# Will this change to a Trainium2 kernel pass its check?

The kernel runs 3 model parts in a row (internlm, longf, tinymoe) on the 8 cores of one Trainium2 chip. It is written with Tile and Bass and kept as a source tree under src/, which a build step joins into one file. The check builds it, runs it in the instruction-level simulator with the race detector on, and compares the outputs with a reference. The source before the change passes.

## The change

~~~diff
--- a/src/common/arena.py
+++ b/src/common/arena.py
@@ -10,13 +10,13 @@
 assert C + 3 * PIECE <= 229344
 SLOTS = [zone + n * PIECE for zone in (A, B, C) for n in range(3)]
 BANKS = {
-    0: "x transposed (chunks 0..7); internlm output, blocks 0..2 and 6, 7; y0 of tile 0 turned back; longf output and down; expert sum",
-    1: "x transposed (chunks 8..15); q/k transposed of tiles 3, 4; weights of unit 9; internlm output, blocks 3..5; y0 turned back; longf down; expert sum",
-    2: "q/k/v, even tiles; scores of unit 9; longf k of tiles 2, 0; weights of odd longf units; longf up; expert sum",
-    3: "q/k/v, odd tiles; scores of unit 9; longf q/v of tiles 2, 0; mix of odd longf units; longf up; gate, even",
-    4: "q/k transposed of tiles 0..2, weights of a unit transposed; x1 transposed; up, even",
-    5: "scores, even units (unit 8 takes 5 and 6); longf k of tile 1; longf up; gate, odd",
-    6: "scores, odd units; longf q/v of tile 1; norms; longf down; up, odd",
+    0: "x transposed (chunks 0..7); internlm output, blocks 0..2; scores of longf unit 12; longf output and down; expert sum",
+    1: "x transposed (chunks 8..15); q/k transposed of tiles 3, 4; weights of unit 9; scores of longf unit 13; internlm output, blocks 3..7; longf down; expert sum",
+    2: "q/k/v, even tiles; scores of unit 9; longf k of tile 1; weights of odd longf units; longf up; y0 turned back; expert sum",
+    3: "q/k/v, odd tiles; scores of unit 9; longf q/v of tile 1; mix of odd longf units; longf up; y0 of tile 0 turned back; gate, even",
+    4: "q/k transposed of tiles 0..2, weights of a unit transposed; x1 transposed; norms; up, even",
+    5: "scores, even units (unit 8 takes 5 and 6); longf k of tile 0; longf up; gate, odd",
+    6: "scores, odd units; longf q/v of tile 0; longf down; up, odd",
     7: "mix of a unit; gates of the expert layer; longf down; selected rows",
 }
 class Places:
--- a/src/common/stream.py
+++ b/src/common/stream.py
@@ -1,11 +1,11 @@
 RING, BIG, PARTS = 16, 4, 3
 def semaphores(tc):
     return [tc.alloc_semaphore(f"ring{n}") for n in range(RING)], [tc.alloc_semaphore(f"big{n}") for n in range(BIG)]
-def small(queue, ring, first, loads):
+def small(nc, ring, first, loads):
     for j, (dst, src) in enumerate(loads, first):
         if j >= RING:
-            queue.wait_ge(ring[j % RING], 16 * (j // RING))
-        queue.dma_start(dst, src).then_inc(ring[j % RING], 16)
+            nc.sync.wait_ge(ring[j % RING], 16 * (j // RING))
+        nc.sync.dma_start(dst, src).then_inc(ring[j % RING], 16)
 def large(nc, big, first, loads):
     for j, (parts, credits) in enumerate(loads, first):
         assert len(parts) == PARTS
--- a/src/internlm/config.py
+++ b/src/internlm/config.py
@@ -8,7 +8,7 @@
 OWN = FIRST + 128
 RANGES = ((0, 384), (768, 640))
 BLOCKS = 8
-STEPS = ((0, 3, 0), (3, 6, 1), (6, 8, 0))
+STEPS = ((0, 3, 0), (3, 6, 1), (6, 8, 1))
 LOAD_X = (0, 1, 9, 12, 13)
 LOAD_GAIN = 2
 LOAD_W = (5, 8)
--- a/src/internlm/deliver.py
+++ b/src/internlm/deliver.py
@@ -14,14 +14,15 @@
 def pe(k):
     pe, t, s = k.nc.tensor, k.t, k.s
     pe.wait_ge(s.ys, 4)
-    for src, bank, n in ((t.yT, 1, 128), (t.yT0, 0, FIRST)):
+    pe.wait_ge(s.ge, 2)
+    for src, bank, n in ((t.yT, 2, 128), (t.yT0, 3, FIRST)):
         for b in range(BLOCKS):
             last = pe.transpose(k.bank16[bank][0:n, 128 * b : 128 * b + 128], src[:, b], t.ident)
         last.then_inc(s.nt, 1)
 def act(k):
     a, t, s = k.nc.scalar, k.t, k.s
     a.wait_ge(s.x1s, 8 * GROUP * (8 + 2 * 4))
-    for n, (dst, bank, rows) in enumerate(((t.yn, 1, 128), (t.yn0, 0, FIRST))):
+    for n, (dst, bank, rows) in enumerate(((t.yn, 2, 128), (t.yn0, 3, FIRST))):
         a.wait_ge(s.nt, n + 1)
         src = k.bank16[bank][0:rows]
         a.copy(dst[:, 0:384].rearrange("t (q b) -> t b q", b=3), src[:, 0:384].rearrange("t (b q) -> t b q", b=3))
--- a/src/internlm/output.py
+++ b/src/internlm/output.py
@@ -4,7 +4,7 @@
 def blocks(k, n):
     lo, hi, bank = STEPS[n]
     return k.bank[bank][:, 0 : OWN * (hi - lo)].rearrange("p (b t) -> p b t", t=OWN)
-def pe(k, n):
+def begin_pe(k, n):
     pe, t, s, y, (lo, hi, _) = k.nc.tensor, k.t, k.s, blocks(k, n), STEPS[n]
     if n == 0:
         for j in range(LOAD_XO - 3, LOAD_XO + 1):
@@ -13,9 +13,9 @@
             pe.wait_ge(k.big[j % BIG], 16 * PARTS * (j // BIG + 1))
         pe.wait_ge(s.xe, 2 * TILES)
     elif n == 1:
-        pe.wait_ge(s.te, UNITS)
+        pe.wait_ge(s.ex, UNITS + 6)
     else:
-        pe.wait_ge(s.ys, 2)
+        pe.wait_ge(s.ys, 3)
     for b in range(lo, hi):
         pe.matmul(y[:, b - lo, 0:FIRST], block(t.xo0, b), t.ident[0:FIRST, 0:FIRST], start=b == lo, stop=False, skip_group_check=True)
     for b in range(lo, hi):
@@ -23,10 +23,12 @@
     if n == 0:
         pe.wait_ge(s.x1r0, EIGHT * CORES * GROUP)
         pe.wait_ge(s.x1r1, EIGHT * CORES * GROUP)
-    for b in range(lo, hi):
-        for c in range(CHUNKS):
-            last = pe.matmul(y[:, b - lo], block(t.wo[:, c], b), t.mixT[:, c // 2, c % 2], start=False, stop=c == CHUNKS - 1, skip_group_check=True)
-    last.then_inc(s.oo, 1)
+def block_pe(k, n, b):
+    pe, t, y, (lo, hi, _) = k.nc.tensor, k.t, blocks(k, n), STEPS[n]
+    for c in range(CHUNKS):
+        last = pe.matmul(y[:, b - lo], block(t.wo[:, c], b), t.mixT[:, c // 2, c % 2], start=False, stop=c == CHUNKS - 1, skip_group_check=True)
+    if b == hi - 1:
+        last.then_inc(k.s.oo, 1)
 def dve(k, n):
     dve, t, y, (lo, hi, _) = k.nc.vector, k.t, blocks(k, n), STEPS[n]
     dve.wait_ge(k.s.oo, n + 1)
--- a/src/internlm/plan.py
+++ b/src/internlm/plan.py
@@ -2,7 +2,7 @@
 from src.common.arena import A, B, R1, R4
 from src.common.routes import IDS, rank
 from src.common.types import BF, F32
-from src.internlm.config import BIG_O, CHUNKS, FIRST, LOAD_GAIN, LOAD_X, LOAD_XO, TILES, columns_of, tile_of
+from src.internlm.config import BIG_O, CHUNKS, FIRST, LOAD_XO, TILES, columns_of, tile_of
 PLACES = {
     "gain": (R1, (128, 16), BF), "cs": (R1 + 32, (128, 2, 5, 64), BF), "ssq": (R1 + 1312, (128, 8), F32), "rms": (R1 + 1344, (128, 8), F32),
     "lnv": (R1 + 1376, (128, 8), F32), "stat": (R1 + 1408, (128, 16, 4), F32), "rot": (R1 + 1664, (128, 2, 4, 3, 64), F32),
@@ -25,9 +25,7 @@
     by_tile = lambda n: ins["internlm_" + n].rearrange("(i p) e -> p i e", p=128)
     gain = (t.gain, ins["internlm_g_a"].rearrange("(p c) -> p c", c=CHUNKS))
     turn = [(t.cs[:, 0], by_tile("cos")), (t.cs[:, 1], by_tile("sin"))]
-    stream.small(nc.sync, k.ring, 0, [*x[0:2], gain])
-    stream.small(nc.scalar, k.ring, LOAD_GAIN + 1, w)
-    stream.small(nc.sync, k.ring, LOAD_X[2], [x[2], *turn, *x[3:5]])
+    stream.small(nc, k.ring, 0, [*x[0:2], gain, *w, x[2], *turn, *x[3:5]])
     for j in range(LOAD_XO - 3, LOAD_XO + 1):
         nc.sync.wait_ge(k.ring[j % stream.RING], 16 * (j // stream.RING))
     for arm in nc.sync.switch_core_id(n=IDS):
--- a/src/longf/attend.py
+++ b/src/longf/attend.py
@@ -12,7 +12,7 @@
     if u == FIRST_UNIT:
         free = [(k.s.ld, 2), (k.s.la, 2), (k.s.con, RANKED)]
     else:
-        free = {2: [(k.s.nv, 2)], 4: [(k.s.ex, u - 3)], 5: [(k.s.ex, u - 3)]}.get(u - FIRST_UNIT, [])
+        free = {2: [(k.s.ys, 2)], 3: [(k.s.te, FIRST_UNIT)], 4: [(k.s.ex, u - 3)], 5: [(k.s.ex, u - 3)]}.get(u - FIRST_UNIT, [])
     if u == FIRST_UNIT + HEADS:
         free = [*free, (k.s.x2h, EIGHT * 3)]
     rows, b = slice(64 * (h % 2), 64 * (h % 2) + 64), h // 2
--- a/src/longf/config.py
+++ b/src/longf/config.py
@@ -12,5 +12,5 @@
 LOCAL_TOKEN = (0, 64, 128, 192, 128, 192, 0, 64)
 LOAD_QKV, LOAD_BQK, LOAD_BV, LOAD_BO, LOAD_VEC, LOAD_BUP, LOAD_BDOWN = (BEFORE + n for n in (2, 6, 7, 8, 16, 17, 18))
 LOADS = 19
-BIG_O, BIG_UP, BIG_DOWN = 4, 5, 7
+BIG_O, BIG_UP, BIG_DOWN = 4, 6, 8
 
--- a/src/longf/mlp.py
+++ b/src/longf/mlp.py
@@ -49,6 +49,7 @@
     if q == 0:
         if tile == 0:
             pe.wait_ge(s.xf, 1)
+            pe.wait_ge(s.ys, 4)
             pe.wait_ge(s.gp, 3)
             pe.wait_ge(k.ring[LOAD_BDOWN % RING], 16 * (LOAD_BDOWN // RING + 1))
             pe.wait_ge(k.big[BIG_DOWN % BIG], 16 * PARTS * (BIG_DOWN // BIG + 1))
--- a/src/longf/plan.py
+++ b/src/longf/plan.py
@@ -21,7 +21,7 @@
 def load_heads(k):
     by_chunk = lambda n: k.ins["longf_" + n].rearrange("(h p c) n -> p h c n", h=2, c=3)
     loads = [(dst.rearrange("p (h c) n -> p h c n", h=2), by_chunk(n)) for dst, n in ((k.t.wq2, "w_q"), (k.t.wk2, "w_k"), (k.t.wv2, "w_v"))]
-    stream.small(k.nc.sync, k.ring, BEFORE, loads)
+    stream.small(k.nc, k.ring, BEFORE, loads)
 def load_small(k):
     t, ins = k.t, k.ins
     column = lambda n, lo, hi: ins["longf_" + n][lo:hi].unsqueeze(1)
@@ -34,7 +34,7 @@
     for j, n in enumerate(("g_a", "b_a", "g_m", "b_m")):
         loads += [(t.vec[64 * h : 64 * h + 64, j], row(n, HALF * h, HALF * h + HALF).to_broadcast([64, HALF])) for h in range(2)]
     loads += [(t.rows[0:1, 0:768], row("b_up", 0, 768)), (t.rows[32:33, 0:768], row("b_down", 0, 768))]
-    stream.small(k.nc.sync, k.ring, LOAD_QKV + 1, loads)
+    stream.small(k.nc, k.ring, LOAD_QKV + 1, loads)
 def load_big(k, j, dst, name, credits):
     src = k.ins["longf_" + name].rearrange("(c p) n -> p c n", p=128)
     stream.large(k.nc, k.big, j, [([(dst[:, c : c + 2], src[:, c : c + 2]) for c in (0, 2, 4)], credits)])
@@ -43,5 +43,5 @@
 def load_up(k):
     load_big(k, BIG_UP, k.t.wu, "w_up", [(k.s.lk, 2), (k.s.lq, 2)])
 def load_down(k):
-    load_big(k, BIG_DOWN, k.t.wd, "w_down", [])
+    load_big(k, BIG_DOWN, k.t.wd, "w_down", [(k.s.lo, 1)])
 
--- a/src/schedule.py
+++ b/src/schedule.py
@@ -14,6 +14,7 @@
     lplan.load_output(k)
     lplan.load_small(k)
     mplan.load_small(k)
+    mplan.load_pieces(k, 0, 1)
 def attention_pe(k):
     turn.pe(k, 0)
     turn.pe(k, 1)
@@ -53,9 +54,9 @@
     attend.turn_pe(k, 9)
     attend.mix_pe(k, 8)
     attend.mix_pe(k, 9)
-    for n in range(3):
-        output.pe(k, n)
-    deliver.pe(k)
+    output.begin_pe(k, 0)
+    for b in range(3):
+        output.block_pe(k, 0, b)
 def attention_act(k):
     k.nc.scalar.preload_act_table_set("natural_log_exp_and_others")
     norm.act(k, 0)
@@ -84,7 +85,6 @@
     attend.exp_act(k, 9)
     attend.turned_act(k, 8)
     attend.turned_act(k, 9)
-    deliver.act(k)
 def attention_dve(k):
     for i in range(2):
         for b in range(2):
@@ -122,8 +122,7 @@
     attend.mixed_dve(k, 8)
     attend.mixed_dve(k, 9)
     deliver.clear_dve(k)
-    for n in range(3):
-        output.dve(k, n)
+    output.dve(k, 0)
 def attention_pool(k):
     consts.pool(k)
     project.sums(k, 0, k.nc.gpsimd)
@@ -138,7 +137,6 @@
     deliver.credit_pool(k)
     handover.pool(k)
     gather.sent_pool(k)
-UNITS = range(10, 16)
 def longf_pe(k):
     warm.pe(k, 20, 6)
     for n in range(2):
@@ -181,32 +179,72 @@
     scatter.pool(k)
 def longf_sp(k):
     lplan.load_up(k)
-    mplan.load_pieces(k, 0, 1)
+    mplan.load_pieces(k, 1, 2)
+def longf_pe(k):
+    warm.pe(k, 14, 6)
+    for n in range(2):
+        lproject.pe(k, n)
+    for u in (10, 11, 12):
+        lattend.scores_pe(k, u)
+    lattend.turn_pe(k, 10)
+    lattend.turn_pe(k, 11)
+    lattend.mix_pe(k, 10)
+    lattend.scores_pe(k, 13)
+    lattend.turn_pe(k, 12)
+    lattend.mix_pe(k, 11)
+    lattend.scores_pe(k, 14)
+    lattend.scores_pe(k, 15)
+    lattend.mix_pe(k, 12)
+    lattend.turn_pe(k, 13)
+    for u in (14, 15):
+        lattend.turn_pe(k, u)
+        lattend.mix_pe(k, u - 1)
+    lattend.mix_pe(k, 15)
+def longf_act(k):
+    for n in range(2):
+        lproject.act(k, n)
+    for step, u in zip("xxtxttxxtxtt", (10, 11, 10, 12, 11, 12, 13, 14, 13, 15, 14, 15)):
+        (lattend.exp_act if step == "x" else lattend.turned_act)(k, u)
+def longf_dve(k):
+    lproject.bias_dve(k)
+    for n in range(2):
+        lproject.dve(k, n)
+    steps = {"m": lattend.max_dve, "w": lattend.weigh_dve, "o": lattend.mixed_dve}
+    for step, u in zip("mmwmwowommwomwowoo", (10, 11, 10, 12, 11, 10, 12, 11, 13, 14, 13, 12, 15, 14, 13, 15, 14, 15)):
+        steps[step](k, u)
+def longf_pool(k):
+    handover.sent_pool(k)
+    handover.halo_pool(k)
+    scatter.pool(k)
+def mlp_sp(k):
     lplan.load_down(k)
-    mplan.load_pieces(k, 1, 6)
-def mlp_sp(k):
-    mplan.load_pieces(k, 6, 9)
+    mplan.load_pieces(k, 2, 5)
 def mlp_pe(k):
     gates.pe(k)
-    warm.pe(k, 8, 6)
+    output.begin_pe(k, 1)
+    for b in (3, 4, 5):
+        output.block_pe(k, 1, b)
     loutput.pe(k)
-    warm.pe(k, 6, 6)
+    output.begin_pe(k, 2)
+    output.block_pe(k, 2, 6)
     loutput.pair_pe(k)
-    warm.pe(k, 6, 6)
+    output.block_pe(k, 2, 7)
+    warm.pe(k, 3, 6)
     mlp.turn_pe(k)
-    warm.pe(k, 12, 6)
+    warm.pe(k, 14, 6)
     for q in range(3):
         mlp.up_pe(k, q)
     for tile in range(2):
         for q in range(3):
             mlp.down_pe(k, tile, q)
-    warm.pe(k, 24, 5)
+    deliver.pe(k)
+    warm.pe(k, 16, 5)
     finish.pe(k)
     warm.pe(k, 8, 5)
     enter.pair_pe(k)
     warm.pe(k, 3, 5)
     enter.pick_pe(k)
-    warm.pe(k, 12, 5)
+    warm.pe(k, 14, 5)
 def mlp_act(k):
     loutput.act(k)
     k.nc.scalar.preload_act_table_set("gelu_apprx_tanh_and_others")
@@ -214,14 +252,17 @@
         mlp.gelu_act(k, q)
     k.nc.scalar.preload_act_table_set("natural_log_exp_and_others")
     parts.copy_act(k)
+    deliver.act(k)
     finish.act(k)
     enter.squares_act(k)
     enter.rms_act(k)
 def mlp_dve(k):
     gates.diagonal_dve(k)
     gates.dve(k)
+    output.dve(k, 1)
     loutput.dve(k)
     mlp.turned_dve(k)
+    output.dve(k, 2)
     loutput.rest_dve(k)
     parts.copy_dve(k)
     parts.add_dve(k)
@@ -234,7 +275,7 @@
     parts.pool(k, 1)
     enter.pool(k)
 def experts_sp(k):
-    mplan.load_pieces(k, 9, 15)
+    mplan.load_pieces(k, 5, 15)
 def experts_pe(k):
     for e in range(5):
         experts.pe(k, "gate", e)
@@ -254,6 +295,7 @@
     reduce.copy_dve(k, 2)
     reduce.add_dve(k)
 def experts_pool(k):
+    deliver.pool(k)
     finish.clear_pool(k)
     finish.pool(k)
     reduce.clear_pool(k)
--- a/src/tinymoe/config.py
+++ b/src/tinymoe/config.py
@@ -10,5 +10,5 @@
 LOAD_GATES, LOAD_GAIN = FIRST + BEFORE, FIRST + BEFORE + 1
 PIECES = [("gate", 0), ("up", 0), ("gate", 1), ("up", 1), ("down", 0), ("gate", 2), ("up", 2), ("down", 1),
           ("gate", 3), ("up", 3), ("down", 2), ("gate", 4), ("up", 4), ("down", 3), ("down", 4)]
-BIG_PIECES = (6, *range(8, 22))
+BIG_PIECES = (5, 7, *range(9, 22))
 
--- a/src/tinymoe/down.py
+++ b/src/tinymoe/down.py
@@ -9,6 +9,7 @@
         y = k.bank[b][0:TOKENS]
         if e == 0 and b == 0:
             pe.wait_ge(s.dc, 1)
+            pe.wait_ge(s.nv, 2)
         for f in range(BLOCKS):
             last = pe.matmul(y, t.hid3[:, e % 2, f], getattr(t, f"piece{j}")[:, f, 512 * b : 512 * b + 512], start=e == 0 and f == 0, stop=False, skip_group_check=True)
         if e == EXPERTS - 1:
--- a/src/tinymoe/experts.py
+++ b/src/tinymoe/experts.py
@@ -10,6 +10,7 @@
     if j == 0:
         pe.wait_ge(s.x5r, EIGHT * SOURCES)
         pe.wait_ge(s.ge, 3)
+        pe.wait_ge(s.nv, 2)
     if e >= 2:
         pe.wait_ge(s.sl if kind == "gate" else s.hd, e - 1)
     pe.wait_ge(k.big[BIG_PIECES[j] % BIG], 16 * PARTS * (BIG_PIECES[j] // BIG + 1))
--- a/src/tinymoe/plan.py
+++ b/src/tinymoe/plan.py
@@ -1,7 +1,9 @@
 from src.common import stream
 from src.common.arena import R1, R2, R4, SLOTS
+from src.common.routes import EIGHT
 from src.common.types import BF, F32
-from src.tinymoe.config import BIG_PIECES, CHUNKS, LOAD_GATES, PIECES, WIDTH
+from src.internlm.config import TILES
+from src.tinymoe.config import BIG_PIECES, CHUNKS, LOAD_GATES, PIECES, SOURCES, WIDTH
 PLACES = {
     "h": (R1 + 41600, (128, 3, 12, 32), BF), "y2": (R2 + 28288, (96, 1536), BF), "part": (R2 + 3712, (96, 1536), F32),
     "sg": (R2 + 19072, (128, 2, 4, 96), F32), "hid3": (R2 + 12928, (128, 2, 4, 96), BF), "s1": (R2 + 35200, (96, 4, 192), F32),
@@ -13,18 +15,23 @@
 LOCAL = "gp gq rq xs hp hw mg mu sl sb hd dw yy pd pa su zy2".split()
 REMOTE = ["x5r", "x6r", "x7r"]
 SENT = ["x5s", "x6s", "x7s"]
-EARLY = 9
+EARLY = 5
 def room(k, j):
     s = k.s
-    if j < 3:
+    if j == 0:
+        return [(s.tx, 2 * TILES), (s.sq, 3 * TILES), (s.acc, TILES)]
+    if j == 1:
         return [(s.lk, 2), (s.lq, 2)]
-    if j < 6:
-        return [(s.oo, 3)]
+    if j < 4:
+        return [(s.oo, 3), (s.up, 1)]
+    if j == 4:
+        return [(s.zz, 1)]
+    entered = [(s.x5r, EIGHT * SOURCES)]
     if j < 9:
-        return [(s.lo, 1), (s.up, 3), (s.dn, 2)]
+        return [(s.lo, 1), (s.up, 3), (s.dn, 2), *entered]
     return [(s.mg, 1), (s.mu, 1), (s.mg, 2), (s.mu, 2), (s.dw, 1), (s.mg, 3)][j - 9 : j - 8]
 def load_small(k):
-    stream.small(k.nc.sync, k.ring, LOAD_GATES, [(k.t.gt, k.ins["tinymoe_gates"][:]), (k.t.gm, k.ins["tinymoe_g_m"].rearrange("(p c) -> p c", c=CHUNKS))])
+    stream.small(k.nc, k.ring, LOAD_GATES, [(k.t.gt, k.ins["tinymoe_gates"][:]), (k.t.gm, k.ins["tinymoe_g_m"].rearrange("(p c) -> p c", c=CHUNKS))])
 def load_pieces(k, lo, hi):
     for j in range(lo, hi):
         kind, e = PIECES[j]
~~~

## Review

The diff moves the internlm output blocks 3 to 7, deliver.pe and deliver.act out of the attention phase in src/schedule.py, and defines longf_pe a second time. Which calls stand ahead and behind on each engine in the old schedule from line 119 on, including the place of deliver.pool and the order in which the phases are run?

~~~text
$ cat -n src/schedule.py | sed -n '119,198p'
119	    attend.mixed_dve(k, 7)
120	    attend.weigh_dve(k, 8)
121	    attend.weigh_dve(k, 9)
122	    attend.mixed_dve(k, 8)
123	    attend.mixed_dve(k, 9)
124	    deliver.clear_dve(k)
125	    for n in range(3):
126	        output.dve(k, n)
127	def attention_pool(k):
128	    consts.pool(k)
129	    project.sums(k, 0, k.nc.gpsimd)
130	    project.sums(k, 1, k.nc.gpsimd)
131	    gather.pool(k, 0)
132	    project.sums(k, 2, k.nc.gpsimd)
133	    gather.pool(k, 1)
134	    project.sums(k, 3, k.nc.gpsimd)
135	    gather.pool(k, 2)
136	    gather.pool(k, 3)
137	    gather.pool(k, 4)
138	    deliver.credit_pool(k)
139	    handover.pool(k)
140	    gather.sent_pool(k)
141	UNITS = range(10, 16)
142	def longf_pe(k):
143	    warm.pe(k, 20, 6)
144	    for n in range(2):
145	        lproject.pe(k, n)
146	    for u in range(10, 14):
147	        lattend.scores_pe(k, u)
148	    for u in UNITS:
149	        lattend.turn_pe(k, u)
150	        if u > 10:
151	            lattend.mix_pe(k, u - 1)
152	        if u + 4 in UNITS:
153	            lattend.scores_pe(k, u + 4)
154	    lattend.mix_pe(k, 15)
155	def longf_act(k):
156	    for n in range(2):
157	        lproject.act(k, n)
158	    lattend.exp_act(k, 10)
159	    lattend.exp_act(k, 11)
160	    for u in UNITS:
161	        if u + 2 in UNITS:
162	            lattend.exp_act(k, u + 2)
163	        lattend.turned_act(k, u)
164	def longf_dve(k):
165	    lproject.bias_dve(k)
166	    for n in range(2):
167	        lproject.dve(k, n)
168	    lattend.max_dve(k, 10)
169	    lattend.max_dve(k, 11)
170	    for u in UNITS:
171	        lattend.weigh_dve(k, u)
172	        if u + 2 in UNITS:
173	            lattend.max_dve(k, u + 2)
174	        if u > 10:
175	            lattend.mixed_dve(k, u - 1)
176	    lattend.mixed_dve(k, 15)
177	def longf_pool(k):
178	    handover.sent_pool(k)
179	    handover.halo_pool(k)
180	    deliver.pool(k)
181	    scatter.pool(k)
182	def longf_sp(k):
183	    lplan.load_up(k)
184	    mplan.load_pieces(k, 0, 1)
185	    lplan.load_down(k)
186	    mplan.load_pieces(k, 1, 6)
187	def mlp_sp(k):
188	    mplan.load_pieces(k, 6, 9)
189	def mlp_pe(k):
190	    gates.pe(k)
191	    warm.pe(k, 8, 6)
192	    loutput.pe(k)
193	    warm.pe(k, 6, 6)
194	    loutput.pair_pe(k)
195	    warm.pe(k, 6, 6)
196	    mlp.turn_pe(k)
197	    warm.pe(k, 12, 6)
198	    for q in range(3):
~~~

Those lines show that deliver.clear_dve stands before output.dve of 0 to 2 and that deliver.pool stands between halo_pool and scatter.pool; the order in which phases run was not in them. The diff changes the free table in src/longf/attend.py. Which bank does each longf unit take for scores, weights and mix, and which waits guard these banks?

~~~text
$ cat -n src/longf/attend.py | sed -n '1,80p'
1	from src.common import softmax
2	from src.common.consts import RANKED
3	from src.common.routes import EIGHT
4	from src.longf.config import FIRST_UNIT, HEADS
5	def where(u):
6	    t, h = divmod(u - FIRST_UNIT, HEADS)
7	    return t, h, 256 + 128 * t
8	def scores_bank(k, u):
9	    return k.bank[(5, 6, 0, 1)[(u - FIRST_UNIT) % 4]]
10	def scores_pe(k, u):
11	    t, h, n = where(u)
12	    if u == FIRST_UNIT:
13	        free = [(k.s.ld, 2), (k.s.la, 2), (k.s.con, RANKED)]
14	    else:
15	        free = {2: [(k.s.nv, 2)], 4: [(k.s.ex, u - 3)], 5: [(k.s.ex, u - 3)]}.get(u - FIRST_UNIT, [])
16	    if u == FIRST_UNIT + HEADS:
17	        free = [*free, (k.s.x2h, EIGHT * 3)]
18	    rows, b = slice(64 * (h % 2), 64 * (h % 2) + 64), h // 2
19	    masks = [(k.t.near, 128)] if t == 0 else [(k.t.far, 0), (k.t.near, 256)]
20	    softmax.scores_pe(k, u, scores_bank(k, u), [(k.t.q[rows, b, 128 * t : 128 * t + 128], k.t.kk[rows, b, 0:n], 0)], masks, free)
21	def max_dve(k, u):
22	    softmax.max_dve(k, u, scores_bank(k, u), where(u)[2])
23	def exp_act(k, u):
24	    softmax.exp_act(k, u, scores_bank(k, u), where(u)[2])
25	def weigh_dve(k, u):
26	    softmax.weigh_dve(k, u, where(u)[2])
27	def turn_pe(k, u):
28	    softmax.turn_pe(k, u, where(u)[2], k.bank16[4 - 2 * (u % 2)], [(k.s.te, u - 1)])
29	def turned_act(k, u):
30	    softmax.turned(k, u, where(u)[2], k.bank16[4 - 2 * (u % 2)], k.nc.scalar)
31	def mix_bank(k, u):
32	    return k.bank[7 - 4 * (u % 2)][0:64, 0:128]
33	def mix_pe(k, u):
34	    t, h, n = where(u)
35	    softmax.mix_pe(k, u, mix_bank(k, u), [k.t.vv[:, j, 64 * h : 64 * h + 64] for j in range(n // 128)], [(k.s.me, max(u - 1, FIRST_UNIT))])
36	def mixed_dve(k, u):
37	    t, h, n = where(u)
38	    softmax.mixed(k, u, mix_bank(k, u), k.t.lmix[:, h, 128 * t : 128 * t + 128], k.nc.vector)
~~~

Those lines show scores of units 10 to 15 on banks 5, 6, 0, 1, 5, 6, turned weights on banks 4 and 2, mix on banks 7 and 3, with every step passed on to softmax from src/common, imported at line 1. Which buffers does softmax rotate by unit, and which counts do its steps wait for and raise, under the new order of units on PE, ACT and DVE?

~~~text
$ cat -n src/common/softmax.py | sed -n '1,80p'
1	from src.common.types import ACT, ALU, X
2	def scores_pe(k, u, s, parts, masks, free):
3	    pe = k.nc.tensor
4	    for sem, value in free:
5	        pe.wait_ge(sem, value)
6	    todo = [(a, b, lo, True) for a, b, lo in parts] + [(k.t.ident, m, lo, False) for m, lo in masks]
7	    for n, (a, b, lo, new) in enumerate(todo):
8	        last = pe.matmul(s[:, lo : lo + b.shape[-1]], a, b, start=new, stop=n == len(todo) - 1, skip_group_check=True)
9	    last.then_inc(k.s.sc, 1)
10	def max_dve(k, u, s, n):
11	    k.nc.vector.wait_ge(k.s.sc, u + 1)
12	    k.nc.vector.tensor_reduce(k.t.stat[:, u, 0:1], s[:, 0:n], X, ALU.max, negate=True).then_inc(k.s.mx, 1)
13	def exp_act(k, u, s, n):
14	    act = k.nc.scalar
15	    if u >= 2:
16	        act.wait_ge(k.s.nm, u - 1)
17	    act.wait_ge(k.s.mx, u + 1)
18	    act.activation(k.t.p[:, u % 2, 0:n], s[:, 0:n], ACT.Exp, bias=k.t.stat[:, u, 0:1], accum_out=k.t.stat[:, u, 1:2]).then_inc(k.s.ex, 1)
19	def weigh_dve(k, u, n):
20	    dve = k.nc.vector
21	    dve.wait_ge(k.s.ex, u + 1)
22	    dve.reciprocal(k.t.stat[:, u, 2:3], k.t.stat[:, u, 1:2]).then_inc(k.s.rc, 1)
23	    if u >= 2:
24	        dve.wait_ge(k.s.pt, u - 1)
25	    dve.wait_ge(k.s.rc, u + 1)
26	    dve.tensor_scalar(k.t.pn[:, u % 2, 0:n], k.t.p[:, u % 2, 0:n], k.t.stat[:, u, 2:3], None, ALU.mult).then_inc(k.s.nm, 1)
27	def turn_pe(k, u, n, bank, free):
28	    pe = k.nc.tensor
29	    for sem, value in free:
30	        pe.wait_ge(sem, value)
31	    pe.wait_ge(k.s.nm, u + 1)
32	    for lo in range(0, n, 128):
33	        last = pe.transpose(bank[:, lo : lo + 128], k.t.pn[:, u % 2, lo : lo + 128], k.t.ident)
34	    last.then_inc(k.s.pt, 1)
35	def turned(k, u, n, bank, engine):
36	    if u >= 2:
37	        engine.wait_ge(k.s.pv, u - 1)
38	    engine.wait_ge(k.s.pt, u + 1)
39	    copy = engine.tensor_copy if engine is k.nc.vector else engine.copy
40	    copy(k.t.pT[:, u % 2, 0:n], bank[:, 0:n]).then_inc(k.s.te, 1)
41	def mix_pe(k, u, mix, values, free):
42	    pe = k.nc.tensor
43	    for sem, value in free:
44	        pe.wait_ge(sem, value)
45	    pe.wait_ge(k.s.te, u + 1)
46	    for j, v in enumerate(values):
47	        last = pe.matmul(mix, v, k.t.pT[:, u % 2, 128 * j : 128 * j + 128], start=j == 0, stop=j == len(values) - 1)
48	    last.then_inc(k.s.pv, 1)
49	def mixed(k, u, mix, dst, engine):
50	    engine.wait_ge(k.s.pv, u + 1)
51	    copy = engine.tensor_copy if engine is k.nc.vector else engine.copy
52	    copy(dst, mix).then_inc(k.s.me, 1)
~~~

Those lines show p, pn and pT rotating by unit modulo 2 under counts nm, pt and pv, and a walk of the new PE, ACT and DVE orders found each count reachable. Open hazards: SBUF shared by pieces 0 to 5, wo, wd and the y tiles; banks 0 to 3 after delayed deliver; counts ys, nv, zz, yy after reordering. Who raises and awaits those counts?

~~~text
$ grep -rnE 's\.(ys|nv|nt|ge|zz|oo|yy|lo|up|acc|sq|tx)\b' src
src/tinymoe/down.py:17:            last.then_inc(s.yy, 1)
src/tinymoe/experts.py:12:        pe.wait_ge(s.ge, 3)
src/tinymoe/reduce.py:7:    k.nc.gpsimd.wait_ge(k.s.zz, 3)
src/tinymoe/reduce.py:13:    k.nc.vector.wait_ge(k.s.yy, b + 1)
src/tinymoe/reduce.py:17:    k.nc.scalar.wait_ge(k.s.yy, b + 1)
src/tinymoe/plan.py:22:        return [(s.oo, 3)]
src/tinymoe/plan.py:24:        return [(s.lo, 1), (s.up, 3), (s.dn, 2)]
src/internlm/turn.py:15:        last.then_inc(k.s.tx, 1)
src/internlm/turn.py:21:        dve.wait_ge(k.s.acc, i - 1)
src/internlm/turn.py:22:    dve.wait_ge(k.s.tx, 2 * i + b + 1)
src/internlm/norm.py:6:    a, t, sq, j = k.nc.scalar, k.t, k.s.sq, LOAD_X[i]
src/internlm/output.py:18:        pe.wait_ge(s.ys, 2)
src/internlm/output.py:29:    last.then_inc(s.oo, 1)
src/internlm/output.py:32:    dve.wait_ge(k.s.oo, n + 1)
src/internlm/output.py:35:        own.then_inc(k.s.ys, 1)
src/internlm/output.py:36:    dve.tensor_copy(t.yT0[:, lo:hi], y[:, :, 0:FIRST]).then_inc(k.s.ys, 1)
src/internlm/project.py:19:        last.then_inc(k.s.acc, 1)
src/internlm/project.py:27:    dve.wait_ge(k.s.sq, 3 * i + 3)
src/internlm/project.py:28:    dve.wait_ge(k.s.acc, i + 1)
src/internlm/project.py:45:    a.wait_ge(k.s.sq, 3 * i + 3)
src/internlm/deliver.py:16:    pe.wait_ge(s.ys, 4)
src/internlm/deliver.py:20:        last.then_inc(s.nt, 1)
src/internlm/deliver.py:25:        a.wait_ge(s.nt, n + 1)
src/internlm/deliver.py:28:        a.copy(dst[:, 384:1024], src[:, 384:1024]).then_inc(s.nv, 1)
src/internlm/deliver.py:31:    g.wait_ge(s.nv, 2)
src/longf/parts.py:22:    dve, t, zz = k.nc.vector, k.t, k.s.zz
src/longf/handover.py:7:    g.wait_ge(s.ys, 1)
src/longf/output.py:23:    last.then_inc(s.lo, 1)
src/longf/output.py:30:    dve.wait_ge(s.lo, 1)
src/longf/mlp.py:40:    last.then_inc(s.up, 1)
src/longf/mlp.py:42:    k.nc.scalar.wait_ge(k.s.up, q + 1)
src/longf/mlp.py:43:    k.nc.scalar.activation(k.t.hid[:, 2 * q : 2 * q + 2].rearrange("p f t -> p (f t)"), k.bank[ROWS[q]], ACT.Gelu_apprx_tanh).then_inc(k.s.ge, 1)
src/longf/mlp.py:57:    pe.wait_ge(s.ge, q + 1)
src/longf/finish.py:17:    dve.wait_ge(s.zz, 3)
src/longf/attend.py:15:        free = {2: [(k.s.nv, 2)], 4: [(k.s.ex, u - 3)], 5: [(k.s.ex, u - 3)]}.get(u - FIRST_UNIT, [])
~~~

The list shows ys raised at src/internlm/output.py:35 under a condition and at line 36, nv raised in deliver, zz bound to a name in src/longf/parts.py, and yy raised in src/tinymoe/down.py. Where does the conditional increment fall, which reads of the banks precede each ys value, and does each step of output read all of the bank before the value that frees it?

~~~text
$ cat -n src/internlm/output.py | sed -n '1,40p'
1	from src.common.routes import CORES, EIGHT
2	from src.common.stream import BIG, PARTS, RING
3	from src.internlm.config import BIG_O, CHUNKS, FIRST, GROUP, LOAD_XO, OWN, STEPS, TILES, UNITS, block
4	def blocks(k, n):
5	    lo, hi, bank = STEPS[n]
6	    return k.bank[bank][:, 0 : OWN * (hi - lo)].rearrange("p (b t) -> p b t", t=OWN)
7	def pe(k, n):
8	    pe, t, s, y, (lo, hi, _) = k.nc.tensor, k.t, k.s, blocks(k, n), STEPS[n]
9	    if n == 0:
10	        for j in range(LOAD_XO - 3, LOAD_XO + 1):
11	            pe.wait_ge(k.ring[j % RING], 16 * (j // RING + 1))
12	        for j in BIG_O:
13	            pe.wait_ge(k.big[j % BIG], 16 * PARTS * (j // BIG + 1))
14	        pe.wait_ge(s.xe, 2 * TILES)
15	    elif n == 1:
16	        pe.wait_ge(s.te, UNITS)
17	    else:
18	        pe.wait_ge(s.ys, 2)
19	    for b in range(lo, hi):
20	        pe.matmul(y[:, b - lo, 0:FIRST], block(t.xo0, b), t.ident[0:FIRST, 0:FIRST], start=b == lo, stop=False, skip_group_check=True)
21	    for b in range(lo, hi):
22	        pe.matmul(y[:, b - lo, FIRST:OWN], block(t.xo, b), t.ident, start=False, stop=False, skip_group_check=True)
23	    if n == 0:
24	        pe.wait_ge(s.x1r0, EIGHT * CORES * GROUP)
25	        pe.wait_ge(s.x1r1, EIGHT * CORES * GROUP)
26	    for b in range(lo, hi):
27	        for c in range(CHUNKS):
28	            last = pe.matmul(y[:, b - lo], block(t.wo[:, c], b), t.mixT[:, c // 2, c % 2], start=False, stop=c == CHUNKS - 1, skip_group_check=True)
29	    last.then_inc(s.oo, 1)
30	def dve(k, n):
31	    dve, t, y, (lo, hi, _) = k.nc.vector, k.t, blocks(k, n), STEPS[n]
32	    dve.wait_ge(k.s.oo, n + 1)
33	    own = dve.tensor_copy(t.yT[:, lo:hi], y[:, :, FIRST:OWN])
34	    if n == 0:
35	        own.then_inc(k.s.ys, 1)
36	    dve.tensor_copy(t.yT0[:, lo:hi], y[:, :, 0:FIRST]).then_inc(k.s.ys, 1)
~~~

The earlier list shows nv, nt and ys crossing in src/internlm/deliver.py, which the diff also rebanks and moves behind the down matmuls of longf. What do deliver.clear_dve, credit_pool, act and pool wait for and raise?

~~~text
$ cat -n src/internlm/deliver.py | sed -n '1,60p'
1	from src.common.exchange import send, signal
2	from src.common.routes import CORES, EIGHT, IDS, order, rank, to_any
3	from src.internlm.config import BLOCKS, FIRST, GROUP, UNITS, columns_of, tile_of
4	def clear_dve(k):
5	    dve, s = k.nc.vector, k.s
6	    dve.wait_ge(s.pv, UNITS)
7	    dve.memset(k.t.y0, 0.0).then_inc(s.zy, 1)
8	def credit_pool(k):
9	    g, s = k.nc.gpsimd, k.s
10	    g.wait_ge(s.zy, 1)
11	    for arm in g.switch_core_id(n=IDS):
12	        for peer in order(0) if rank(arm) == 0 else ():
13	            signal(g, arm, peer, s.y0c, s.y0cs)
14	def pe(k):
15	    pe, t, s = k.nc.tensor, k.t, k.s
16	    pe.wait_ge(s.ys, 4)
17	    for src, bank, n in ((t.yT, 1, 128), (t.yT0, 0, FIRST)):
18	        for b in range(BLOCKS):
19	            last = pe.transpose(k.bank16[bank][0:n, 128 * b : 128 * b + 128], src[:, b], t.ident)
20	        last.then_inc(s.nt, 1)
21	def act(k):
22	    a, t, s = k.nc.scalar, k.t, k.s
23	    a.wait_ge(s.x1s, 8 * GROUP * (8 + 2 * 4))
24	    for n, (dst, bank, rows) in enumerate(((t.yn, 1, 128), (t.yn0, 0, FIRST))):
25	        a.wait_ge(s.nt, n + 1)
26	        src = k.bank16[bank][0:rows]
27	        a.copy(dst[:, 0:384].rearrange("t (q b) -> t b q", b=3), src[:, 0:384].rearrange("t (b q) -> t b q", b=3))
28	        a.copy(dst[:, 384:1024], src[:, 384:1024]).then_inc(s.nv, 1)
29	def pool(k):
30	    g, t, s = k.nc.gpsimd, k.t, k.s
31	    g.wait_ge(s.nv, 2)
32	    g.wait_ge(s.y0c, 1)
33	    for arm in g.switch_core_id(n=IDS):
34	        i, first = tile_of(rank(arm)), FIRST * (tile_of(rank(arm)) - 1)
35	        for lo, at, n in columns_of(rank(arm)):
36	            send(g, to_any(arm, 0), t.y0[:, i, lo : lo + n], t.yn[:, at : at + n], s.y0r, s.y0s)
37	            send(g, to_any(arm, 0), t.y0[first : first + FIRST, 0, lo : lo + n], t.yn0[:, at : at + n], s.y0r, s.y0s)
38	def arrived_sp(k):
39	    sp, s = k.nc.sync, k.s
40	    sp.wait_ge(s.y0s, EIGHT * 4)
41	    for arm in sp.switch_core_id(n=IDS):
42	        if rank(arm) == 0:
43	            sp.wait_ge(s.y0cs, CORES)
44	            sp.wait_ge(s.y0r, EIGHT * CORES * 4)
45	    sp.clobber_nop([sp.lower_ap(k.t.y0)])
46	    sp.nop().then_inc(s.y0d, 1)
~~~

The diff keeps wo, mixT, xo0 and the y tiles live until after the longf attention. At which arena addresses does src/internlm/plan.py place these tiles, for comparison with the longf tiles and the piece slots?

~~~text
$ cat -n src/internlm/plan.py | sed -n '1,50p'
1	from src.common import stream
2	from src.common.arena import A, B, R1, R4
3	from src.common.routes import IDS, rank
4	from src.common.types import BF, F32
5	from src.internlm.config import BIG_O, CHUNKS, FIRST, LOAD_GAIN, LOAD_X, LOAD_XO, TILES, columns_of, tile_of
6	PLACES = {
7	    "gain": (R1, (128, 16), BF), "cs": (R1 + 32, (128, 2, 5, 64), BF), "ssq": (R1 + 1312, (128, 8), F32), "rms": (R1 + 1344, (128, 8), F32),
8	    "lnv": (R1 + 1376, (128, 8), F32), "stat": (R1 + 1408, (128, 16, 4), F32), "rot": (R1 + 1664, (128, 2, 4, 3, 64), F32),
9	    "qk": (R1 + 7808, (128, 2, 3, 128), BF), "qkT": (R1 + 9344, (128, 3, 640), BF), "v": (R1 + 13184, (128, 5, 128), BF), "hT": (R1 + 14464, (128, 2, 16, 128), BF),
10	    "p": (R1 + 22656, (128, 2, 640), BF), "pn": (R1 + 25216, (128, 2, 640), BF), "pT": (R1 + 27776, (128, 2, 640), BF),
11	    "mine": (R1 + 30336, (128, 5, 256), BF), "xo": (R1 + 32896, (128, 1024), BF), "xo0": (R1 + 34944, (32, 1024), BF),
12	    "yT": (R1 + 36992, (128, 8, 128), BF), "yT0": (R1 + 39040, (128, 8, 32), BF), "yn": (R1 + 39552, (128, 1024), BF), "yn0": (R1 + 30336, (32, 1024), BF),
13	    "junk": (R4, (128, 2048), BF), "y0": (R1 + 1664, (128, 5, 2048), BF),
14	    "x": (A, (128, 5, 2048), BF), "wq": (A + 20480, (128, 16, 256), BF), "wk": (A + 28672, (128, 16, 128), BF), "wv": (A + 32768, (128, 16, 128), BF),
15	    "wo": (B, (128, 16, 1024), BF), "mixT": (B + 32768, (128, 8, 2, 160), BF),
16	}
17	LOCAL = "idl con sq tx xe acc rp ra ve kt ke sc mx ex rc nm pt te pv me oo ys nt nv zy".split()
18	REMOTE = ["x1r0", "x1r1", "y0c", "y0r"]
19	SENT = ["x1s", "y0cs", "y0s"]
20	def load(k):
21	    nc, t, ins = k.nc, k.t, k.ins
22	    x = [(t.x[:, i], ins["internlm_x"][128 * i : 128 * i + 128, :]) for i in range(TILES)]
23	    by_chunk = lambda n: ins["internlm_" + n].rearrange("(p c) n -> p c n", c=CHUNKS)
24	    w = [(dst[:, 8 * h : 8 * h + 8], by_chunk(n)[:, 8 * h : 8 * h + 8]) for h in range(2) for dst, n in ((t.wq, "w_q"), (t.wk, "w_k"), (t.wv, "w_v"))]
25	    by_tile = lambda n: ins["internlm_" + n].rearrange("(i p) e -> p i e", p=128)
26	    gain = (t.gain, ins["internlm_g_a"].rearrange("(p c) -> p c", c=CHUNKS))
27	    turn = [(t.cs[:, 0], by_tile("cos")), (t.cs[:, 1], by_tile("sin"))]
28	    stream.small(nc.sync, k.ring, 0, [*x[0:2], gain])
29	    stream.small(nc.scalar, k.ring, LOAD_GAIN + 1, w)
30	    stream.small(nc.sync, k.ring, LOAD_X[2], [x[2], *turn, *x[3:5]])
31	    for j in range(LOAD_XO - 3, LOAD_XO + 1):
32	        nc.sync.wait_ge(k.ring[j % stream.RING], 16 * (j // stream.RING))
33	    for arm in nc.sync.switch_core_id(n=IDS):
34	        me = rank(arm)
35	        rows = [(t.xo, 128 * tile_of(me), 128), (t.xo0, FIRST * (tile_of(me) - 1), FIRST)]
36	        own = [(dst[:, to : to + n], ins["internlm_x"][r : r + m, lo : lo + n]) for dst, r, m in rows for lo, to, n in columns_of(me)]
37	        for j, (dst, src) in enumerate(own, LOAD_XO - 3):
38	            nc.sync.dma_start(dst, src).then_inc(k.ring[j % stream.RING], 16)
39	def load_output(k):
40	    nc, src = k.nc, k.ins["internlm_w_o"].rearrange("(c p) n -> p c n", p=128)
41	    for arm in nc.sync.switch_core_id(n=IDS):
42	        for j in BIG_O:
43	            (lo, to, n), (lo2, to2, n2) = columns_of(rank(arm))
44	            for a, b, m in ((lo, to, n), (lo2, to2, n2 // 2), (lo2 + n2 // 2, to2 + n2 // 2, n2 // 2)):
45	                nc.sync.dma_start(k.t.wo[:, 4 * j : 4 * j + 4, b : b + m], src[:, 4 * j : 4 * j + 4, a : a + m]).then_inc(k.big[j % stream.BIG], 16)
~~~

Those lines place y0 from R1 + 1664, p, pn and pT after it, yn last, wo and mixT from B, and x from A; own raises ys in step 0 alone, so ys 3 follows both reads of step 1. Where does src/longf/plan.py, named in the diff, place wq2, wk2, wv2, wu, wd and its other tiles, against A, B and R1?

~~~text
$ cat -n src/longf/plan.py | sed -n '1,47p'
1	from src.common import stream
2	from src.common.arena import C, R1, R2
3	from src.common.types import BF, F32
4	from src.internlm.config import LOADS as BEFORE
5	from src.longf.config import BIG_DOWN, BIG_O, BIG_UP, HALF, LOAD_QKV
6	PLACES = {
7	    "q": (R2, (128, 2, 256), BF), "kk": (R2 + 1024, (128, 2, 384), BF), "vv": (R2 + 2560, (128, 3, 192), BF),
8	    "lx": (R2 + 3712, (128, 2, 2, 3, 128), BF), "lown": (R2 + 8320, (128, 2, 3, 64), BF), "lmix": (R2 + 9088, (64, 3, 256), BF),
9	    "mixo": (R2 + 10624, (128, 6, 64), BF), "tmp": (R2 + 11392, (128, 384), F32), "x1": (R2 + 12928, (128, 384), F32),
10	    "x1b": (R2 + 14464, (128, 384), BF), "x1T": (R2 + 15232, (128, 3, 2, 64), BF), "xg": (R2 + 16000, (128, 4, 3, 2, 64), BF), "hid": (R2 + 19072, (128, 6, 256), BF),
11	    "part2": (R2 + 22144, (128, 2, 768), BF), "got2": (R2 + 28288, (128, 4, 384), BF), "sum2": (R2 + 31360, (128, 2, 384), F32),
12	    "y1b": (R2 + 34432, (128, 384), BF), "rows": (R2 + 35200, (128, 1536), BF), "vec": (R2 + 38272, (128, 4, 384), BF),
13	    "bqk": (R2 + 41344, (128, 4), BF), "bqf": (R2 + 41376, (128, 4), F32), "bn": (R2 + 41408, (128, 6), F32), "mv": (R2 + 41440, (128, 2), F32),
14	    "ln": (R2 + 41472, (128, 8), F32),
15	    "wq2": (C, (128, 6, 192), BF), "wk2": (C + 2304, (128, 6, 192), BF), "wv2": (C + 4608, (128, 6, 192), BF), "wo2": (C + 6912, (128, 6, 768), BF),
16	    "wu": (C + 16128, (128, 6, 768), BF), "wd": (C + 25344, (128, 6, 768), BF), "y1": (R2 + 22144, (128, 8, 384), BF),
17	}
18	LOCAL = "bb lk lq ld la lo st pr rs ct xb xf xt xv up ge dn dc dd zz yb zy1".split()
19	REMOTE = ["x2r0", "x2r1", "x2o", "x2h", "x3r", "x4r", "x4b", "y1c", "y1r"]
20	SENT = ["x2s", "x2hs", "x3s", "x4s", "y1cs", "y1s"]
21	def load_heads(k):
22	    by_chunk = lambda n: k.ins["longf_" + n].rearrange("(h p c) n -> p h c n", h=2, c=3)
23	    loads = [(dst.rearrange("p (h c) n -> p h c n", h=2), by_chunk(n)) for dst, n in ((k.t.wq2, "w_q"), (k.t.wk2, "w_k"), (k.t.wv2, "w_v"))]
24	    stream.small(k.nc.sync, k.ring, BEFORE, loads)
25	def load_small(k):
26	    t, ins = k.t, k.ins
27	    column = lambda n, lo, hi: ins["longf_" + n][lo:hi].unsqueeze(1)
28	    row = lambda n, lo, hi: ins["longf_" + n][lo:hi].unsqueeze(0)
29	    loads = [
30	        (t.bqk[:, 0:1], column("b_q", 0, 128)), (t.bqk[:, 1:2], column("b_k", 0, 128)),
31	        (t.bqk[0:64, 2:3], column("b_q", 128, 192)), (t.bqk[64:128, 2:3], column("b_k", 128, 192)),
32	        (t.rows[64:65, 0:192], row("b_v", 0, 192)), (t.rows[0:1, 768:1536], row("b_o", 0, 768)),
33	    ]
34	    for j, n in enumerate(("g_a", "b_a", "g_m", "b_m")):
35	        loads += [(t.vec[64 * h : 64 * h + 64, j], row(n, HALF * h, HALF * h + HALF).to_broadcast([64, HALF])) for h in range(2)]
36	    loads += [(t.rows[0:1, 0:768], row("b_up", 0, 768)), (t.rows[32:33, 0:768], row("b_down", 0, 768))]
37	    stream.small(k.nc.sync, k.ring, LOAD_QKV + 1, loads)
38	def load_big(k, j, dst, name, credits):
39	    src = k.ins["longf_" + name].rearrange("(c p) n -> p c n", p=128)
40	    stream.large(k.nc, k.big, j, [([(dst[:, c : c + 2], src[:, c : c + 2]) for c in (0, 2, 4)], credits)])
41	def load_output(k):
42	    load_big(k, BIG_O, k.t.wo2, "w_o", [])
43	def load_up(k):
44	    load_big(k, BIG_UP, k.t.wu, "w_up", [(k.s.lk, 2), (k.s.lq, 2)])
45	def load_down(k):
46	    load_big(k, BIG_DOWN, k.t.wd, "w_down", [])
~~~

The diff rewrites the texts of BANKS and leaves SLOTS and PIECES as they are. What are the offsets of A, B, C, R1, R2 and R4 and the length of a piece in src/common/arena.py, so that each piece slot can be set against x, wo, mixT and the longf weights?

~~~text
$ cat -n src/common/arena.py | sed -n '1,40p'
1	from src.common.types import BF, F32
2	CONST = 16512
3	R1 = CONST + 2880
4	R2 = R1 + 43904
5	R4 = R2 + 41504
6	A = R4 + 10336
7	PIECE = 12288
8	B = A + 3 * PIECE
9	C = B + 37888
10	assert C + 3 * PIECE <= 229344
11	SLOTS = [zone + n * PIECE for zone in (A, B, C) for n in range(3)]
12	BANKS = {
13	    0: "x transposed (chunks 0..7); internlm output, blocks 0..2 and 6, 7; y0 of tile 0 turned back; longf output and down; expert sum",
14	    1: "x transposed (chunks 8..15); q/k transposed of tiles 3, 4; weights of unit 9; internlm output, blocks 3..5; y0 turned back; longf down; expert sum",
15	    2: "q/k/v, even tiles; scores of unit 9; longf k of tiles 2, 0; weights of odd longf units; longf up; expert sum",
16	    3: "q/k/v, odd tiles; scores of unit 9; longf q/v of tiles 2, 0; mix of odd longf units; longf up; gate, even",
17	    4: "q/k transposed of tiles 0..2, weights of a unit transposed; x1 transposed; up, even",
18	    5: "scores, even units (unit 8 takes 5 and 6); longf k of tile 1; longf up; gate, odd",
19	    6: "scores, odd units; longf q/v of tile 1; norms; longf down; up, odd",
20	    7: "mix of a unit; gates of the expert layer; longf down; selected rows",
21	}
22	class Places:
23	    def __init__(self, tensors):
24	        self.tensors, self.used = tensors, set()
25	    def __getattr__(self, name):
26	        self.used.add(name)
27	        return self.tensors[name]
28	def place(nc, places):
29	    return Places({n: nc.alloc_sbuf_tensor_at(n, list(shape), dtype, offset=at)[:] for n, (at, shape, dtype) in places.items()})
30	def banks(nc):
31	    every = nc.alloc_psum_tensor("banks", [128, 8, 512], F32)
32	    return [every[:, b] for b in range(8)], [every[:, b].bitcast(BF) for b in range(8)], every[:]
~~~

The diff rewrites room in src/tinymoe/plan.py. Which slot does each piece take, and which tinymoe tiles lie in R1, R2 and R4, where yn and yn0 now stay in use until deliver.pool, the first step of experts_pool?

~~~text
$ cat -n src/tinymoe/plan.py | sed -n '1,40p'
1	from src.common import stream
2	from src.common.arena import R1, R2, R4, SLOTS
3	from src.common.types import BF, F32
4	from src.tinymoe.config import BIG_PIECES, CHUNKS, LOAD_GATES, PIECES, WIDTH
5	PLACES = {
6	    "h": (R1 + 41600, (128, 3, 12, 32), BF), "y2": (R2 + 28288, (96, 1536), BF), "part": (R2 + 3712, (96, 1536), F32),
7	    "sg": (R2 + 19072, (128, 2, 4, 96), F32), "hid3": (R2 + 12928, (128, 2, 4, 96), BF), "s1": (R2 + 35200, (96, 4, 192), F32),
8	    "got": (R4, (96, 8, 192), F32), "gm": (R4 + 6400, (128, 12), BF), "gt": (R4 + 6432, (96, 5), BF),
9	    "gtf": (R4 + 6464, (96, 5), F32), "gb": (R4 + 6496, (128, 5, 96), F32), "xn": (R4 + 8416, (128, 384), BF), "hown": (R4 + 9184, (128, 12, 32), BF),
10	    "tb": (R4 + 9952, (96, 192), BF), "diag": (R2 + 3712, (96, 5, 96), BF),
11	    **{f"piece{j}": (SLOTS[j % len(SLOTS)], (128, 4, 1536) if kind == "down" else (128, 12, 512), BF) for j, (kind, _) in enumerate(PIECES)},
12	}
13	LOCAL = "gp gq rq xs hp hw mg mu sl sb hd dw yy pd pa su zy2".split()
14	REMOTE = ["x5r", "x6r", "x7r"]
15	SENT = ["x5s", "x6s", "x7s"]
16	EARLY = 9
17	def room(k, j):
18	    s = k.s
19	    if j < 3:
20	        return [(s.lk, 2), (s.lq, 2)]
21	    if j < 6:
22	        return [(s.oo, 3)]
23	    if j < 9:
24	        return [(s.lo, 1), (s.up, 3), (s.dn, 2)]
25	    return [(s.mg, 1), (s.mu, 1), (s.mg, 2), (s.mu, 2), (s.dw, 1), (s.mg, 3)][j - 9 : j - 8]
26	def load_small(k):
27	    stream.small(k.nc.sync, k.ring, LOAD_GATES, [(k.t.gt, k.ins["tinymoe_gates"][:]), (k.t.gm, k.ins["tinymoe_g_m"].rearrange("(p c) -> p c", c=CHUNKS))])
28	def load_pieces(k, lo, hi):
29	    for j in range(lo, hi):
30	        kind, e = PIECES[j]
31	        dst, src = getattr(k.t, f"piece{j}"), k.ins["tinymoe_w_" + kind][e]
32	        if kind == "down":
33	            src = src.rearrange("(f p) n -> p f n", p=128)
34	            parts = [(dst[:, :, lo : lo + 512], src[:, :, lo : lo + 512]) for lo in range(0, WIDTH, 512)]
35	        else:
36	            src = src.rearrange("(p c) n -> p c n", c=CHUNKS)
37	            of = lambda ap, c: ap.rearrange("p (a b) n -> p b a n", b=3)[:, c] if j < EARLY else ap[:, 4 * c : 4 * c + 4]
38	            parts = [(of(dst, c), of(src, c)) for c in range(3)]
39	        stream.large(k.nc, k.big, BIG_PIECES[j], [(parts, room(k, j))])
~~~

Those lines put pieces 0 to 2 over x and the projection weights, 3 to 5 over wo and mixT, 6 to 8 over the longf weights in C, and no longf tile in R1. Open: readers of x in slot 0, banks of the up, pair, finish and enter steps against banks 0 to 3, and arrived_sp's place. Which lines use PSUM banks, x, ROWS and arrived_sp?

~~~text
$ grep -rnE 'bank(16)?\[|ROWS =|arrived_sp|t\.x\[|k\.psum|zz,' src
src/tinymoe/gates.py:18:    pe.matmul(k.bank[7][:, 0 : EXPERTS * TOKENS], t.ones[0:TOKENS, :], t.diag.rearrange("t e u -> t (e u)"), start=True, stop=True).then_inc(s.gq, 1)
src/tinymoe/gates.py:22:    dve.tensor_copy(t.gb.rearrange("p e t -> p (e t)"), k.bank[7][:, 0 : EXPERTS * TOKENS]).then_inc(s.gp, 1)
src/tinymoe/down.py:9:        y = k.bank[b][0:TOKENS]
src/tinymoe/experts.py:7:    return k.bank[BANK[kind][e % 2]][:, 0 : BLOCKS * TOKENS]
src/tinymoe/reduce.py:7:    k.nc.gpsimd.wait_ge(k.s.zz, 3)
src/tinymoe/reduce.py:14:    k.nc.vector.tensor_copy(k.t.part[:, 512 * b : 512 * b + 512], k.bank[b][0:TOKENS]).then_inc(k.s.pd, 1)
src/tinymoe/reduce.py:18:    k.nc.scalar.copy(k.t.part[:, 512 * b : 512 * b + 512], k.bank[b][0:TOKENS]).then_inc(k.s.pa, 1)
src/tinymoe/config.py:7:SOURCES, ROWS = 3, 32
src/tinymoe/enter.py:12:    k.nc.tensor.matmul(k.bank[4][:, 388:389], k.t.pair, k.t.ln[:, 4:5], start=True, stop=True).then_inc(k.s.rq, 1)
src/tinymoe/enter.py:16:    a.activation(t.ln[:, 5:6], k.bank[4][:, 388:389], ACT.Ln, scale=1.0 / HALF, bias=t.eps6).then_inc(rq, 1)
src/tinymoe/enter.py:30:                out = k.bank[7][64 * copy + 32 * h : 64 * copy + 32 * h + 32, ROWS * c : ROWS * c + ROWS]
src/tinymoe/enter.py:37:    rows = k.bank[7][:, 0 : ROWS * CHUNKS].rearrange("p (c t) -> p c t", c=CHUNKS)
src/schedule.py:265:ARRIVAL = (deliver.arrived_sp,)
src/internlm/turn.py:9:    chunks = t.x[:, i].rearrange("t (p c) -> t c p", c=CHUNKS)
src/internlm/turn.py:14:            last = pe.transpose(k.bank16[b][:, 128 * c : 128 * c + 128], chunks[:, 8 * b + c], t.ident)
src/internlm/turn.py:24:    dve.tensor_tensor(t.hT[:, i % 2, 8 * b : 8 * b + 8], k.bank16[b].rearrange("p (c t) -> p c t", c=8), gain, ALU.mult).then_inc(k.s.xe, 1)
src/internlm/norm.py:10:    a.activation(t.junk, t.x[:, i], ACT.Square, accum_out=t.ssq[:, i : i + 1]).then_inc(sq, 1)
src/internlm/output.py:6:    return k.bank[bank][:, 0 : OWN * (hi - lo)].rearrange("p (b t) -> p b t", t=OWN)
src/internlm/project.py:6:    pe, t, acc = k.nc.tensor, k.t, k.bank[2 + i % 2]
src/internlm/project.py:29:    heads = k.bank[2 + i % 2][:, 0:384].rearrange("t (h e) -> t h e", h=3)
src/internlm/project.py:47:    a.activation(t.v[:, i], k.bank[2 + i % 2][:, 384:512], ACT.Copy, scale=t.rms[:, i : i + 1]).then_inc(k.s.ve, 1)
src/internlm/plan.py:22:    x = [(t.x[:, i], ins["internlm_x"][128 * i : 128 * i + 128, :]) for i in range(TILES)]
src/internlm/attend.py:6:        return i, g, 128 * (i + 1), k.bank[5 + g], k.bank16[4]
src/internlm/attend.py:8:    return i, g, 640, two.rearrange("p b n -> p (b n)"), k.bank16[1 if g else 4]
src/internlm/attend.py:32:    softmax.mix_pe(k, u, k.bank[7][:, 0:128], [k.t.v[:, j] for j in range(i + 1)], [(k.s.ve, i + 1), (k.s.me, u)])
src/internlm/attend.py:35:    softmax.mixed(k, u, k.bank[7][:, 0:128], k.t.mine[:, i, 128 * g : 128 * g + 128], k.nc.vector)
src/internlm/deliver.py:19:            last = pe.transpose(k.bank16[bank][0:n, 128 * b : 128 * b + 128], src[:, b], t.ident)
src/internlm/deliver.py:26:        src = k.bank16[bank][0:rows]
src/internlm/deliver.py:38:def arrived_sp(k):
src/internlm/heads.py:4:    return k.bank16[4 if i < 3 else 1][:, 0:384].rearrange("e (h t) -> e h t", h=3)
src/common/warm.py:4:        k.nc.tensor.matmul(k.bank[bank], k.t.ident, rows, start=True, stop=True)
src/common/layernorm.py:11:    return k.bank[4][:, 384:386]
src/common/softmax.py:33:        last = pe.transpose(bank[:, lo : lo + 128], k.t.pn[:, u % 2, lo : lo + 128], k.t.ident)
src/common/softmax.py:40:    copy(k.t.pT[:, u % 2, 0:n], bank[:, 0:n]).then_inc(k.s.te, 1)
src/longf/parts.py:24:    dve.tensor_tensor(t.sum2, t.got2[:, 0:2], t.got2[:, 2:4], ALU.add).then_inc(zz, 1)
src/longf/parts.py:26:    dve.wait_ge(zz, 1)
src/longf/parts.py:27:    dve.tensor_tensor(t.x1, t.x1, t.sum2[:, 0], ALU.add).then_inc(zz, 1)
src/longf/parts.py:28:    dve.wait_ge(zz, 2)
src/longf/parts.py:29:    dve.tensor_tensor(t.x1, t.x1, t.sum2[:, 1], ALU.add).then_inc(zz, 1)
src/longf/output.py:13:    y = [k.bank[0][64 * h : 64 * h + 64, 0:HALF] for h in range(2)]
(55 lines in all)
~~~

Those lines show x read at turn.py:14 and norm.py:10, pair sums on bank 4, loutput on bank 0, zz raised after sums in parts.py, and ARRIVAL at src/schedule.py:265; the longf mlp banks were cut off. Which banks does up take, where is ARRIVAL used, who calls stream.small, and how does large wait on big?

~~~text
$ grep -rnE 'stream\.small|ARRIVAL|experts_sp|big\[j % BIG\]|ROWS\[|ROWS = |ROWS, |BANK = |s\.ge, q|credits|k\.bank\[\(?[0-9a-z, ()]*\]?.*(HALF|range)|s\.ex, UNITS|for .*load_pieces' src
src/tinymoe/gates.py:18:    pe.matmul(k.bank[7][:, 0 : EXPERTS * TOKENS], t.ones[0:TOKENS, :], t.diag.rearrange("t e u -> t (e u)"), start=True, stop=True).then_inc(s.gq, 1)
src/tinymoe/experts.py:5:BANK = {"gate": (3, 5), "up": (4, 6)}
src/tinymoe/config.py:7:SOURCES, ROWS = 3, 32
src/tinymoe/plan.py:27:    stream.small(k.nc.sync, k.ring, LOAD_GATES, [(k.t.gt, k.ins["tinymoe_gates"][:]), (k.t.gm, k.ins["tinymoe_g_m"].rearrange("(p c) -> p c", c=CHUNKS))])
src/tinymoe/enter.py:5:from src.tinymoe.config import CHUNKS, HALF, LOAD_GAIN, ROWS, SOURCES
src/tinymoe/enter.py:16:    a.activation(t.ln[:, 5:6], k.bank[4][:, 388:389], ACT.Ln, scale=1.0 / HALF, bias=t.eps6).then_inc(rq, 1)
src/tinymoe/enter.py:37:    rows = k.bank[7][:, 0 : ROWS * CHUNKS].rearrange("p (c t) -> p c t", c=CHUNKS)
src/main.py:41:    section(k, "arrival", None, {"y0": k.s.y0d}, schedule.ARRIVAL)
src/schedule.py:236:def experts_sp(k):
src/schedule.py:265:ARRIVAL = (deliver.arrived_sp,)
src/schedule.py:267:EXPERTS = (experts_sp, experts_pool, experts_pe, experts_act, experts_dve)
src/internlm/output.py:6:    return k.bank[bank][:, 0 : OWN * (hi - lo)].rearrange("p (b t) -> p b t", t=OWN)
src/internlm/output.py:13:            pe.wait_ge(k.big[j % BIG], 16 * PARTS * (j // BIG + 1))
src/internlm/project.py:29:    heads = k.bank[2 + i % 2][:, 0:384].rearrange("t (h e) -> t h e", h=3)
src/internlm/plan.py:28:    stream.small(nc.sync, k.ring, 0, [*x[0:2], gain])
src/internlm/plan.py:29:    stream.small(nc.scalar, k.ring, LOAD_GAIN + 1, w)
src/internlm/plan.py:30:    stream.small(nc.sync, k.ring, LOAD_X[2], [x[2], *turn, *x[3:5]])
src/internlm/attend.py:32:    softmax.mix_pe(k, u, k.bank[7][:, 0:128], [k.t.v[:, j] for j in range(i + 1)], [(k.s.ve, i + 1), (k.s.me, u)])
src/common/stream.py:10:    for j, (parts, credits) in enumerate(loads, first):
src/common/stream.py:13:            nc.sync.wait_ge(big[j % BIG], 16 * PARTS * (j // BIG))
src/common/stream.py:14:        for sem, value in credits:
src/common/stream.py:17:            nc.sync.dma_start(dst, src).then_inc(big[j % BIG], 16)
src/longf/output.py:13:    y = [k.bank[0][64 * h : 64 * h + 64, 0:HALF] for h in range(2)]
src/longf/output.py:27:    dve, t, s, y = k.nc.vector, k.t, k.s, k.bank[0][:, 0:HALF]
src/longf/mlp.py:6:ROWS = (2, 3, 5)
src/longf/mlp.py:25:    pe, t, s, acc = k.nc.tensor, k.t, k.s, k.bank[ROWS[q]]
src/longf/mlp.py:43:    k.nc.scalar.activation(k.t.hid[:, 2 * q : 2 * q + 2].rearrange("p f t -> p (f t)"), k.bank[ROWS[q]], ACT.Gelu_apprx_tanh).then_inc(k.s.ge, 1)
src/longf/mlp.py:57:    pe.wait_ge(s.ge, q + 1)
src/longf/project.py:6:KBANK, QBANK = (2, 5), (3, 6)
src/longf/plan.py:24:    stream.small(k.nc.sync, k.ring, BEFORE, loads)
src/longf/plan.py:37:    stream.small(k.nc.sync, k.ring, LOAD_QKV + 1, loads)
src/longf/plan.py:38:def load_big(k, j, dst, name, credits):
src/longf/plan.py:40:    stream.large(k.nc, k.big, j, [([(dst[:, c : c + 2], src[:, c : c + 2]) for c in (0, 2, 4)], credits)])
~~~

The result gives ROWS = (2, 3, 5), QBANK (3, 6), KBANK (2, 5), the large wait at stream.py:13, ARRIVAL used at src/main.py:41, and small callers in three plan files that the diff adapts. It does not show where the arrival section stands among the phases, so that order stays open. Does the changed kernel pass with the hazards weighed this way?

## Verdict

1. The change delays internlm blocks 3 to 7 and deliver, reorders longf units, and moves loads.
2. Bank 0: unit 12 waits ys 2, raised by output.py:36 in step 0 after both copies, as line 35 raises ys in step 0 alone. Bank 1: unit 13 waits te 10; step 1 waits ex 16, after scores of unit 13 were read; step 2 waits ys 3; down waits ys 4.
3. Banks 2 and 3: ROWS is (2, 3, 5), so ge 2 frees them for deliver; gate (bank 3) and down (bank 2) wait nv 2.
4. Softmax buffers alternate by unit; nm, pt, pv, te and me stay reachable in the new PE, ACT and DVE orders.
5. SBUF: piece 0 covers x tiles 0 to 2, read at turn.py:14 and norm.py:10; tx, sq and acc cover them. Pieces 2 and 3 wait oo 3. Piece 4 waits zz 1, which DVE raises after output.dve of step 2. Piece 5 waits up 3, behind those matmuls on PE. The longf PLACES hold no R1 tile.
6. Big counts: stream.py:13 waits for the earlier load of the same semaphore, so values stay ordered.
7. Open: arrived_sp waits y0s, now sent from experts_pool; an arrival section ahead of mlp_sp on SP would block load_down and deadlock. Its place was not read. It likely follows safely, so the weight falls on passing.

Forecast: passes.

## The check

~~~text
tile_stack_internlm_longf_tinymoe.py: 38 modules, 1504 lines
Relative error of output 0 in the simulator: 3.439e-03
Relative error of output 1 in the simulator: 5.692e-03
Relative error of output 2 in the simulator: 6.726e-03
1 passed
~~~

## What the pass rests on

The check passed with relative errors of at most 6.726e-03, which leaves open which wait carries the safety. Step 2 waits ys 3 before it writes bank 1, which step 1 also used, and of the calls in mlp_pe loutput.pe stands between the two steps on PE, while gates.pe stands ahead of step 1. Does loutput.pe wait for a DVE count raised after output.dve of step 1, which would cover the same order?

~~~text
$ cat -n src/longf/output.py | sed -n '1,50p'
1	from src.common import layernorm
2	from src.common.consts import PAIR
3	from src.common.routes import SIXTEEN
4	from src.common.stream import BIG, PARTS, RING
5	from src.longf.config import BIG_O, CHUNKS, FIRST_UNIT, HALF, HEADS, LOAD_BO, LOAD_VEC, OWNERS, UNITS
6	def pe(k):
7	    pe, t, s = k.nc.tensor, k.t, k.s
8	    pe.wait_ge(k.ring[LOAD_BO % RING], 16 * (LOAD_BO // RING + 1))
9	    pe.wait_ge(k.big[BIG_O % BIG], 16 * PARTS * (BIG_O // BIG + 1))
10	    pe.wait_ge(s.ex, FIRST_UNIT + UNITS)
11	    pe.wait_ge(s.con, PAIR)
12	    pe.wait_ge(s.x2o, SIXTEEN * 3 * OWNERS)
13	    y = [k.bank[0][64 * h : 64 * h + 64, 0:HALF] for h in range(2)]
14	    for h in range(2):
15	        pe.matmul(y[h], t.ones[0:1, 0:64], t.rows[0:1, 768 + HALF * h : 768 + HALF * h + HALF], start=True, stop=False, skip_group_check=True)
16	    for c in range(3):
17	        for h in range(2):
18	            pe.matmul(y[h].rearrange("t (q c) -> t c q", c=3)[:, c], t.lown[:, h, c], t.ident, start=False, stop=False, skip_group_check=True)
19	    pe.wait_ge(s.x3r, SIXTEEN * 4 * HEADS)
20	    for c in range(CHUNKS):
21	        for h in range(2):
22	            last = pe.matmul(y[h], t.mixo[:, c], t.wo2[:, c, HALF * h : HALF * h + HALF], start=False, stop=c == CHUNKS - 1, skip_group_check=True)
23	    last.then_inc(s.lo, 1)
24	def pair_pe(k):
25	    layernorm.pair_pe(k, 0)
26	def dve(k):
27	    dve, t, s, y = k.nc.vector, k.t, k.s, k.bank[0][:, 0:HALF]
28	    for j in range(LOAD_VEC - 7, LOAD_VEC + 1):
29	        dve.wait_ge(k.ring[j % RING], 16 * (j // RING + 1))
30	    dve.wait_ge(s.lo, 1)
31	    layernorm.stats_dve(k, 0, y)
32	    layernorm.spread_dve(k, 0)
33	    layernorm.centre_dve(k, y, t.vec[:, 0])
34	    layernorm.scale_dve(k, 0, 1, t.x1b, t.vec[:, 1]).then_inc(s.xb, 1)
35	def rest_dve(k):
36	    layernorm.scale_dve(k, 0, 1, k.t.x1, k.t.vec[:, 1]).then_inc(k.s.xf, 1)
37	def act(k):
38	    layernorm.deviation_act(k, 0)
~~~

The earlier listing showed src/internlm/output.py as it stood before the change. Now that src/ holds the changed kernel, how do the lines of begin_pe and block_pe read, so that the wait of step 2 on ys can be weighed and quoted exactly?

~~~text
$ cat -n src/internlm/output.py | sed -n '1,40p'
1	from src.common.routes import CORES, EIGHT
2	from src.common.stream import BIG, PARTS, RING
3	from src.internlm.config import BIG_O, CHUNKS, FIRST, GROUP, LOAD_XO, OWN, STEPS, TILES, UNITS, block
4	def blocks(k, n):
5	    lo, hi, bank = STEPS[n]
6	    return k.bank[bank][:, 0 : OWN * (hi - lo)].rearrange("p (b t) -> p b t", t=OWN)
7	def begin_pe(k, n):
8	    pe, t, s, y, (lo, hi, _) = k.nc.tensor, k.t, k.s, blocks(k, n), STEPS[n]
9	    if n == 0:
10	        for j in range(LOAD_XO - 3, LOAD_XO + 1):
11	            pe.wait_ge(k.ring[j % RING], 16 * (j // RING + 1))
12	        for j in BIG_O:
13	            pe.wait_ge(k.big[j % BIG], 16 * PARTS * (j // BIG + 1))
14	        pe.wait_ge(s.xe, 2 * TILES)
15	    elif n == 1:
16	        pe.wait_ge(s.ex, UNITS + 6)
17	    else:
18	        pe.wait_ge(s.ys, 3)
19	    for b in range(lo, hi):
20	        pe.matmul(y[:, b - lo, 0:FIRST], block(t.xo0, b), t.ident[0:FIRST, 0:FIRST], start=b == lo, stop=False, skip_group_check=True)
21	    for b in range(lo, hi):
22	        pe.matmul(y[:, b - lo, FIRST:OWN], block(t.xo, b), t.ident, start=False, stop=False, skip_group_check=True)
23	    if n == 0:
24	        pe.wait_ge(s.x1r0, EIGHT * CORES * GROUP)
25	        pe.wait_ge(s.x1r1, EIGHT * CORES * GROUP)
26	def block_pe(k, n, b):
27	    pe, t, y, (lo, hi, _) = k.nc.tensor, k.t, blocks(k, n), STEPS[n]
28	    for c in range(CHUNKS):
29	        last = pe.matmul(y[:, b - lo], block(t.wo[:, c], b), t.mixT[:, c // 2, c % 2], start=False, stop=c == CHUNKS - 1, skip_group_check=True)
30	    if b == hi - 1:
31	        last.then_inc(k.s.oo, 1)
32	def dve(k, n):
33	    dve, t, y, (lo, hi, _) = k.nc.vector, k.t, blocks(k, n), STEPS[n]
34	    dve.wait_ge(k.s.oo, n + 1)
35	    own = dve.tensor_copy(t.yT[:, lo:hi], y[:, :, FIRST:OWN])
36	    if n == 0:
37	        own.then_inc(k.s.ys, 1)
38	    dve.tensor_copy(t.yT0[:, lo:hi], y[:, :, 0:FIRST]).then_inc(k.s.ys, 1)
~~~

The arrival section was left open, since its place among the phases had not been read. In src/main.py, which sections run in which order, and does arrived_sp stand behind the section that now holds deliver.pool?

~~~text
$ grep -rnE 'section\(' src/main.py
16:def section(k, name, begun, outputs, programs):
37:    section(k, "attention", k.s.go1, {}, schedule.ATTENTION)
38:    section(k, "longf", k.s.go2, {}, schedule.LONGF)
39:    section(k, "mlp", k.s.go3, {}, schedule.MLP)
40:    section(k, "experts", k.s.go4, {"y1": k.s.y1d, "y2": k.s.y2d}, schedule.EXPERTS)
41:    section(k, "arrival", None, {"y0": k.s.y0d}, schedule.ARRIVAL)
~~~

src/main.py:37-41 shows arrival last, behind experts, which closes the deadlock risk. The read lines of loutput.pe wait for ring, big, ex, con, x2o and x3r; none of them names ys. With the value of step 2 lowered from ys 3 to ys 2, which step 0 already reaches, does the race detector report bank 1 between PE and DVE?

In begin_pe of src/internlm/output.py the wait for ys 3 holds step 2 until DVE has copied step 1 out of bank 1, which STEPS now gives to both. The value 2 is reached by step 0 alone (one from line 37, one from line 38), so with it the PE matmuls that begin_pe issues for blocks 6 and 7 would overwrite bytes of blocks 3 and 4 with nothing ordering them behind the two DVE copies. The kernel should fail with a data race on bank 1.

~~~diff
--- a/src/internlm/output.py
+++ b/src/internlm/output.py
@@ -15,7 +15,7 @@
     elif n == 1:
         pe.wait_ge(s.ex, UNITS + 6)
     else:
-        pe.wait_ge(s.ys, 3)
+        pe.wait_ge(s.ys, 2)
     for b in range(lo, hi):
         pe.matmul(y[:, b - lo, 0:FIRST], block(t.xo0, b), t.ident[0:FIRST, 0:FIRST], start=b == lo, stop=False, skip_group_check=True)
     for b in range(lo, hi):
~~~

Data race: the detector likely names a RaceCondition between a PE matmul of begin_pe in step 2 (line 20 or 22) and a DVE tensor_copy of step 1 (line 35 or 38) of src/internlm/output.py.

~~~text
tile_stack_internlm_longf_tinymoe.py: 38 modules, 1504 lines
E   concourse.bass_interp.WorkerRaceCondition: Worker process crashed during simulation: 1 (exit code 1), 3 (exit code 1), 5 (exit code 1)
E   Worker 1 raised bass_rust.PsumBankConflict: PSUM bank conflict (core 0): PE WRITE(banks) and the earlier DVE READ(banks) both use PSUM bank 1, partitions 0-31, and nothing orders them: the earlier instruction is DVE instruction #116 and engine PE is only synchronized with DVE instructions through #113. Two engines may not access one 2048-byte PSUM bank within the same 32-partition quadrant at the same time, reads included and whether or not their bytes overlap (here partitions 0-127 on DVE and 0-127 on PE): the bank is one single-ported RAM per partition and the hardware does not arbitrate. On trn2 the NEFF runs to completion and NRT reports TRAINIUM_NC_ERROR_TYPE_PSUM_COLLISION (NRT_EXEC_COMPLETED_WITH_ERR, code 1004), a colliding read can return corrupted data and a colliding Activation or DVE write is mostly dropped; measured for every pairing of a PE write, an Activation read or write and a DVE read or write in one block, clean across quadrants and across banks. Order the two with a semaphore wait, or put them on different banks. (neuron-cc's scheduler fences such pairs, in a
E   Prior Instruction I-16404 : DVE TensorCopy out=[dt.bfloat16@timed_kernel/yT0_124_set+96:[[256, 128], [1, 96]]] in=[dt.float32@banks_set+512:[[4096, 128], [160, 3], [1, 32]]]  update:S[ys]++1 layer=timed_kernel
E   Current Instruction I-16101 :  PE Matmult wait:S[ys]>=2 out=[dt.float32@banks_set+512:[[4096, 128], [1, 32]]] in=[dt.bfloat16@timed_kernel/ident_94_set:[[128, 32], [1, 32]], dt.bfloat16@timed_kernel/xo0_122_set+768:[[1024, 32], [1, 128]]] start_tensor_calc=True stop_tensor_calc=False tile_size=(32, 128) tile_position=(0, 0)  layer=timed_kernel
E   Prior READ AP: PhysicalAccessPattern(ap=[[4096, 128], [160, 3], [1, 32]], offset=512, dtype=dt.float32, dynamic_ap_info=None, memref='banks', memsetref='banks_set', shape_register=None, bass_ap=None)
E   Current WRITE AP: PhysicalAccessPattern(ap=[[4096, 128], [1, 32]], offset=512, dtype=dt.float32, dynamic_ap_info=None, memref='banks', memsetref='banks_set', shape_register=None, bass_ap=None)
E   Prior Instruction Traceback:
E     File "test_sim_stack_internlm_longf_tinymoe.py", line 1161, in test_tile_stack_internlm_longf_tinymoe
E       _rtest()
E     File "test_sim_stack_internlm_longf_tinymoe.py", line 867, in test_tile_stack_internlm_longf_tinymoe
E       _ret = tile_stack_internlm_longf_tinymoe_kernel(tc, ins, outs)
E     File "src/main.py:39, in tile_stack_internlm_longf_tinymoe_kernel
E       section(k, "mlp", k.s.go3, {}, schedule__MLP)
E     File "src/main.py:23, in section
E       program(k)
E     File "src/schedule.py:262, in schedule__mlp_dve
E       internlm_output__dve(k, 1)
E     File "src/internlm/output.py:38, in internlm_output__dve
E       dve.tensor_copy(t.yT0[:, lo:hi], y[:, :, 0:internlm_config__FIRST]).then_inc(k.s.ys, 1)
E   Current Instruction Traceback:
E     File "test_sim_stack_internlm_longf_tinymoe.py", line 1161, in test_tile_stack_internlm_longf_tinymoe
E       _rtest()
E     File "test_sim_stack_internlm_longf_tinymoe.py", line 867, in test_tile_stack_internlm_longf_tinymoe
E       _ret = tile_stack_internlm_longf_tinymoe_kernel(tc, ins, outs)
E     File "src/main.py:39, in tile_stack_internlm_longf_tinymoe_kernel
E       section(k, "mlp", k.s.go3, {}, schedule__MLP)
E     File "src/main.py:23, in section
E       program(k)
E     File "src/schedule.py:228, in schedule__mlp_pe
E       internlm_output__begin_pe(k, 2)
E     File "src/internlm/output.py:20, in internlm_output__begin_pe
E       pe.matmul(y[:, b - lo, 0:internlm_config__FIRST], internlm_config__block(t.xo0, b), t.ident[0:internlm_config__FIRST, 0:internlm_config__FIRST], start=b == lo, stop=False, skip_group_check=True)
E   (The other workers' errors are in this exception's `raised`, and on stderr.)
1 failed
~~~

## Why

STEPS now puts steps 1 and 2 of the internlm output in PSUM bank 1, and begin_pe in src/internlm/output.py makes step 2 wait for ys 3. Lines 37 and 38 raise ys to 2 in step 0; line 38 raises it to 3 in step 1, after the copy of line 35. With ys 2 instead, the run failed: worker 1 raised PsumBankConflict inside a WorkerRaceCondition, naming the PE matmul of line 20 against the DVE copy of line 38. That isolates this wait; the changed banks of deliver, the piece loads and the reordered longf units passed together and were not isolated. In both passing versions step 2 waited for the ys count raised by the last copy of the earlier step in its bank; with a count one lower, the changed kernel failed.

Read before the verdict: src/schedule.py:119-198, src/longf/attend.py:1-80, src/common/softmax.py:1-80, src/internlm/output.py:1-40, src/internlm/deliver.py:1-60, src/internlm/plan.py:1-50, src/longf/plan.py:1-47, src/common/arena.py:1-40, src/tinymoe/plan.py:1-40.
